# Will this change to a Trainium2 kernel pass its check?

The kernel runs 3 model parts in a row (lintf, moonenc, read2) on the 8 cores of one Trainium2 chip. It is written with Tile and Bass and kept as a source tree under src/, which a build step joins into one file. The check builds it, runs it in the instruction-level simulator with the race detector on, and compares the outputs with a reference. The source before the change passes.

## The change

~~~diff
--- a/src/lintf/merge.py
+++ b/src/lintf/merge.py
@@ -14,9 +14,10 @@
         mm.chain(pe, banks.bank(K.pairs, n)[:96, :], [(K.c.ident1[:], L.xo[:, 512 * n : 512 * n + 512])], stop=False)
 def columns(K):
     pe, act, c = K.pe, K.act, K.c
+    pe.wait_ge(K.vec, 2)
     for n in ("l.b_mup", "m.g_a0", "m.g_m0", "m.g_a1", "m.g_m1"):
         pe.wait_ge(K.ring[N[n] % RING], 16 * (N[n] // RING + 1))
-    up, gains = banks.half(K.pairs, 2)[:, :8], banks.half(K.pairs, 3)[: MC.KP, :16]
+    up, gains = banks.half(K.pairs, 6)[:, :8], banks.half(K.pairs, 7)[: MC.KP, :16]
     vectors.turn(pe, c, up, C.VEC_UP, 1, 512, 4)
     vectors.turn(pe, c, gains, MC.VEC, 4, MC.D, MC.KB).then_inc(K.vec, 1)
     act.wait_ge(K.vec, 3)
--- a/src/lintf/mix.py
+++ b/src/lintf/mix.py
@@ -1,17 +1,18 @@
 from src.common import banks, exchange, mm
 from src.common.names import AF, OP, P
 from src.lintf.project import DONE, V
-PE = {"scores": (1, 5), "k": (3, 7), "states": (4, 9), "out": (8, 10), "turned": (11, 12)}
+PE = {"k": (1, 6), "scores": (2, 7), "states": (4, 9), "out": (5, 10), "turned": (11, 12)}
 AC = {"k": (1, 4), "states": (3, 6), "turned": (7, 8)}
 TURNED_K = (range(3), range(3, 5))
 SLOTS = (range(3), range(3, 5))
-SCORES, OUT, TURNED = ((4, 6), (4, 5)), (2, 6), (3, 7)
+KTURN, SCORES, OUT, TURNED = (2, 0), ((3, 0), (4, 5)), (2, 6), (3, 7)
 def turned_k(K, g):
     pe, act, L, M = K.pe, K.act, K.l, K.lm
     tiles = TURNED_K[g]
-    out = banks.half(K.pairs, 0)
-    pe.wait_ge(M.dv1, DONE[g]["k"])
-    pe.wait_ge(*((M.ac2, AC["k"][0]) if g else (M.ac1, 18)))
+    out = banks.half(K.pairs, KTURN[g])
+    pe.wait_ge(M.dv1, DONE[1]["k"] if g else 27)
+    if g:
+        pe.wait_ge(M.dv2, 2)
     mm.turn(pe, K.c.ident, [(out[:, n * P : (n + 1) * P], L.kT[:, c * P : (c + 1) * P]) for n, c in enumerate(tiles)]).then_inc(M.pe2, 1)
     act.wait_ge(M.pe2, PE["k"][g])
     dst = L.ktok[:, tiles[0] : tiles[-1] + 1, :].rearrange("p c e -> p (c e)")
@@ -19,7 +20,8 @@
 def scores(K, g):
     pe, L, M = K.pe, K.l, K.lm
     pe.wait_ge(M.dv1, DONE[g]["q"])
-    pe.wait_ge(*((M.dv2, 2) if g else (M.ac1, V[0])))
+    if g == 0:
+        pe.wait_ge(M.ac1, 16)
     for i in range(3):
         tok = slice((3 * g + i) * P, (3 * g + i + 1) * P)
         for h in range(2):
@@ -40,8 +42,7 @@
     act.wait_ge(K.made, 11)
     pe.wait_ge(M.ac2, AC["k"][g])
     pe.wait_ge(M.ac1, V[g])
-    if g:
-        pe.wait_ge(M.ac2, AC["states"][0])
+    pe.wait_ge(*((M.ac2, AC["states"][0]) if g else (M.ac1, 18)))
     acc = banks.bank(K.pairs, 1)
     for s in slots:
         out = acc[:, (s - slots[0]) * 130 : (s - slots[0] + 1) * 130]
@@ -56,8 +57,6 @@
     pe, L, M = K.pe, K.l, K.lm
     pe.wait_ge(M.dv2, 2 * g + 2)
     pe.wait_ge(M.ac1, V[g])
-    if g == 0:
-        pe.wait_ge(K.vec, 5)
     for i in range(3 * g, 3 * g + 3):
         tok = slice(i * P, (i + 1) * P)
         out = banks.bank(K.pairs, OUT[g])[:, (i % 3) * 130 : (i % 3 + 1) * 130]
--- a/src/lintf/program.py
+++ b/src/lintf/program.py
@@ -16,46 +16,46 @@
     norm1.rows(K)
     norm1.turns(K, 0)
     norm1.columns(K)
-    spin(7, 3)
     norm1.turns(K, 1)
-    spin(7, 1)
+    merge.columns(K)
     norm1.turns(K, 2)
-    spin(7, 2)
+    spin(4, 2)
     norm1.out(K, 0, K.act, range(8))
     project.sums(K, 0, "kqv")
     project.elu_act(K, 0)
     project.elu_dve(K, 0, "k")
     for i in range(3, 6):
         norm1.turns(K, i)
-    spin(7, 2)
+    spin(7, 3)
     norm1.out(K, 1, K.dve, range(4, 8))
     norm1.out(K, 1, K.act, range(4))
     project.v_out(K, 0)
     project.elu_dve(K, 0, "q")
-    project.sums(K, 1, "kq")
-    mix.scores(K, 0)
+    def between():
+        mix.turned_k(K, 0)
+        mix.scores(K, 0)
+    project.sums(K, 1, "kq", between)
     for h in range(2):
         mix.masked(K, 0, h)
-    mix.turned_k(K, 0)
+    mix.states(K, 0)
     project.elu_act(K, 1)
     project.sums(K, 1, "v")
-    mix.states(K, 0)
     project.v_out(K, 1)
-    project.elu_dve(K, 1, "k")
-    project.elu_dve(K, 1, "q")
-    merge.columns(K)
+    mix.outputs(K, 0)
+    for s in "kq":
+        project.elu_dve(K, 1, s)
+    mix.turned_k(K, 1)
     mix.scores(K, 1)
     for h in range(2):
         mix.masked(K, 1, h)
-    mix.turned_k(K, 1)
-    mix.outputs(K, 0)
     mix.states(K, 1)
     mix.divided(K, 0)
-    spin(3, 1)
+    spin(2, 1)
     mix.outputs(K, 1)
     mix.divided(K, 1)
     mix.turned(K, 0)
     merge.residual(K)
+    spin(5, 2)
     mix.turned(K, 1)
     mix.send(K)
 def run(K):
--- a/src/lintf/project.py
+++ b/src/lintf/project.py
@@ -16,12 +16,12 @@
     ones = K.c.ones[row, :].unsqueeze(1).to_broadcast([1, 3, P])
     acc = {s: banks.bank(K.pairs, BANKS[g][s])[:, : C.HALF] for s in names}
     if g == 0:
-        pe.wait_ge(K.vec, 2)
+        pe.wait_ge(K.vec, 5)
         for s in names:
             for n in ("b_" + s, "w" + s):
                 pe.wait_ge(K.ring[N["l." + n] % RING], 16 * (N["l." + n] // RING + 1))
     else:
-        pe.wait_ge(M.dv2 if "v" in names else M.dv1, 2 if "v" in names else DONE[0]["k"])
+        pe.wait_ge(M.ac1 if "v" in names else M.dv1, V[0] if "v" in names else DONE[0]["k"])
     for s in names:
         bias = K.c.rows[row, BIAS[s] : BIAS[s] + P]
         out = acc[s].rearrange("p (i t) -> p i t", i=3)
--- a/src/order.py
+++ b/src/order.py
@@ -1,7 +1,10 @@
+EARLY = ("l.g_a", "l.b_a", "l.g_m", "l.b_m", "l.b_mup", "m.g_a0", "m.g_m0", "m.g_a1", "m.g_m1")
+FIRST = (
+    "l.x0", "l.x1", "l.x2", "l.x3", "l.b_k", "l.b_q", "l.b_v", "l.wk", "l.wq", "l.x4", "l.wv", "l.x5",
+    "l.b_o", "l.wo0", "l.wo1", "l.wu0", "l.wu1", "l.wd", "l.b_mdown", "m.b_dn",
+)
 OWN = ("l.xo", "m.cos", "m.sin")
 REST = (
-    "l.x0", "l.x1", "l.x2", "l.g_a", "l.b_a", "l.g_m", "l.b_m", "l.b_k", "l.b_q", "l.b_v", "l.wk", "l.wq", "l.x3", "l.wv", "l.x4", "l.x5",
-    "l.b_mup", "m.g_a0", "m.g_m0", "m.g_a1", "m.g_m1", "l.b_o", "l.b_mdown", "m.b_dn", "l.wo0", "l.wo1", "l.wu0", "l.wu1", "l.wd",
     ("lm", "land_mix", 16), ("lm", "out_mix", 16), "m.up0", "m.b_up0",
     ("lm", "land_h3", 16), ("lm", "out_h", 64), "r.tab0", "m.wq0", "m.wk0", "m.wv0",
     ("lm", "land_p3", 16), ("lm", "out_p", 64), "m.wo0", "r.tab1",
@@ -10,6 +13,5 @@
     ("mm", "land_qkv1", 16), ("mm", "out_qkv1", 32), "m.dn1", "r.g_m", "r.g_out", "r.tab3",
     ("mm", "land_mix1", 16), ("mm", "out_mix1", 16), "r.tab4", "r.gate", "r.up", "r.tab5", "r.wd",
 )
-_NAMES = [x for x in REST if isinstance(x, str)]
-N = {name: n for n, name in enumerate(_NAMES[:16] + list(OWN) + _NAMES[16:])}
+N = {name: n for n, name in enumerate(EARLY + FIRST + OWN + tuple(x for x in REST if isinstance(x, str)))}
 
--- a/src/schedule.py
+++ b/src/schedule.py
@@ -28,11 +28,12 @@
     K.ins = {n: {k[len(n) + 1 :]: v for k, v in ins.items() if k.startswith(n + "_")} for n in ("lintf", "moonenc", "read2")}
     return K
 def weights(K):
-    pid = K.act.partition_id()
-    own = lintf_loads.own(K.l, K.ins["lintf"], pid) | moonenc_loads.own(K.c, K.ins["moonenc"], pid)
-    stream.run(K.act, K, order.OWN, order.N, own)
     loads = lintf_loads.loads(K.l, K.c, K.ins["lintf"]) | moonenc_loads.loads(K.m, K.c, K.ins["moonenc"]) | read2_loads.loads(K.r, K.ins["read2"])
-    stream.run(K.sp, K, order.REST, order.N, loads)
+    stream.run(K.act, K, order.EARLY, order.N, loads)
+    stream.run(K.sp, K, order.FIRST, order.N, loads)
+    pid = K.sp.partition_id()
+    loads |= lintf_loads.own(K.l, K.ins["lintf"], pid) | moonenc_loads.own(K.c, K.ins["moonenc"], pid)
+    stream.run(K.sp, K, order.OWN + order.REST, order.N, loads)
 def spread_results(K, y0, y1):
     K.pool.wait_ge(K.rm.land_h2, 16)
     exchange.gather(K.pool, y0[:, :, :], K.l.y[:], K.rm.land_y0, K.rm.sent, "R p f -> S R p f")
~~~

## Review

The diff moves PE work of turned_k, scores and merge.columns onto other banks and rewrites several waits in src/lintf/mix.py. Which banks, semaphore counts and waits does that file use before the change?

~~~text
$ cat -n src/lintf/mix.py | sed -n '1,80p'
1	from src.common import banks, exchange, mm
2	from src.common.names import AF, OP, P
3	from src.lintf.project import DONE, V
4	PE = {"scores": (1, 5), "k": (3, 7), "states": (4, 9), "out": (8, 10), "turned": (11, 12)}
5	AC = {"k": (1, 4), "states": (3, 6), "turned": (7, 8)}
6	TURNED_K = (range(3), range(3, 5))
7	SLOTS = (range(3), range(3, 5))
8	SCORES, OUT, TURNED = ((4, 6), (4, 5)), (2, 6), (3, 7)
9	def turned_k(K, g):
10	    pe, act, L, M = K.pe, K.act, K.l, K.lm
11	    tiles = TURNED_K[g]
12	    out = banks.half(K.pairs, 0)
13	    pe.wait_ge(M.dv1, DONE[g]["k"])
14	    pe.wait_ge(*((M.ac2, AC["k"][0]) if g else (M.ac1, 18)))
15	    mm.turn(pe, K.c.ident, [(out[:, n * P : (n + 1) * P], L.kT[:, c * P : (c + 1) * P]) for n, c in enumerate(tiles)]).then_inc(M.pe2, 1)
16	    act.wait_ge(M.pe2, PE["k"][g])
17	    dst = L.ktok[:, tiles[0] : tiles[-1] + 1, :].rearrange("p c e -> p (c e)")
18	    act.activation(dst, out[:, : len(tiles) * P], AF.Copy).then_inc(M.ac2, 1)
19	def scores(K, g):
20	    pe, L, M = K.pe, K.l, K.lm
21	    pe.wait_ge(M.dv1, DONE[g]["q"])
22	    pe.wait_ge(*((M.dv2, 2) if g else (M.ac1, V[0])))
23	    for i in range(3):
24	        tok = slice((3 * g + i) * P, (3 * g + i + 1) * P)
25	        for h in range(2):
26	            rows = slice(64 * h, 64 * h + 64)
27	            out = banks.bank(K.pairs, SCORES[g][h])[:, i * P : (i + 1) * P]
28	            m = pe.matmul(out, L.kT[rows, tok], L.qT[rows, tok], start=True, stop=True, skip_group_check=True)
29	            if i == 2:
30	                m.then_inc(M.pe2, 1)
31	def masked(K, g, h):
32	    dve, L, M = K.dve, K.l, K.lm
33	    dve.wait_ge(M.pe2, PE["scores"][g] + h)
34	    src = banks.bank(K.pairs, SCORES[g][h])[:, : 3 * P].rearrange("p (i t) -> p i t", t=P)
35	    mask = K.c.mask[:].unsqueeze(1).to_broadcast([P, 3, P])
36	    dve.tensor_tensor(L.A[:, h, 3 * g : 3 * g + 3, :], src, mask, OP.mult).then_inc(M.dv2, 1)
37	def states(K, g):
38	    pe, act, L, M = K.pe, K.act, K.l, K.lm
39	    slots = SLOTS[g]
40	    act.wait_ge(K.made, 11)
41	    pe.wait_ge(M.ac2, AC["k"][g])
42	    pe.wait_ge(M.ac1, V[g])
43	    if g:
44	        pe.wait_ge(M.ac2, AC["states"][0])
45	    acc = banks.bank(K.pairs, 1)
46	    for s in slots:
47	        out = acc[:, (s - slots[0]) * 130 : (s - slots[0] + 1) * 130]
48	        last = mm.chain(pe, out, [(L.ktok[:, c, :], L.va[:, c].rearrange("p h e -> p (h e)")) for c in range(s + 1)])
49	    last.then_inc(M.pe2, 1)
50	    act.wait_ge(M.pe2, PE["states"][g])
51	    src = acc[:, : len(slots) * 130].rearrange("p (s e) -> p s e", e=130)
52	    for h in range(2):
53	        rows, cols = slice(64 * h, 64 * h + 64), slice(65 * h, 65 * h + 65)
54	        act.activation(L.state[rows, slots[0] : slots[-1] + 1, cols], src[rows, :, cols], AF.Copy).then_inc(M.ac2, 1)
55	def outputs(K, g):
56	    pe, L, M = K.pe, K.l, K.lm
57	    pe.wait_ge(M.dv2, 2 * g + 2)
58	    pe.wait_ge(M.ac1, V[g])
59	    if g == 0:
60	        pe.wait_ge(K.vec, 5)
61	    for i in range(3 * g, 3 * g + 3):
62	        tok = slice(i * P, (i + 1) * P)
63	        out = banks.bank(K.pairs, OUT[g])[:, (i % 3) * 130 : (i % 3 + 1) * 130]
64	        for h in range(2):
65	            last = mm.chain(pe, out[:, 65 * h : 65 * h + 65], [(L.A[:, h, i, :], L.va[:, i, h, :])], start=h == 0, stop=i == 0)
66	        if i in (1, 4):
67	            pe.wait_ge(M.ac2, AC["states"][g])
68	        if i:
69	            last = mm.chain(pe, out, [(L.qT[:, tok], L.state[:, i - 1, :])], start=False)
70	    last.then_inc(M.pe2, 1)
71	def divided(K, g):
72	    dve, L, M = K.dve, K.l, K.lm
73	    dve.wait_ge(M.pe2, PE["out"][g])
74	    tiles = slice(3 * g, 3 * g + 3)
75	    out = banks.bank(K.pairs, OUT[g])[:, :390].rearrange("p (i h e) -> p i h e", i=3, h=2)
76	    den = L.den[:, tiles, :]
77	    dve.tensor_scalar(den, out[:, :, :, 64], 1e-6, None, OP.add).then_inc(M.dv2, 1)
78	    dve.wait_ge(M.dv2, 3 * g + 5)
79	    dve.reciprocal(den, den).then_inc(M.dv2, 1)
80	    dve.wait_ge(M.dv2, 3 * g + 6)
~~~

The file fixes mix.py banks: turned_k half 0, scores 4 6 and 4 5, states bank 1, out 2 and 6, and several of its dv1 and ac1 waits lean on DONE and V from project.py, which the diff also edits. Where do project.sums, elu_act, elu_dve and v_out place their banks, in what order do they increment ac1, dv1 and pe1, and does sums take a callback named between?

~~~text
$ cat -n src/lintf/project.py | sed -n '1,80p'
1	from src.common import banks
2	from src.common.names import AF, OP, P
3	from src.common.stream import RING
4	from src.lintf import config as C
5	from src.order import N
6	BANKS = ({"q": 4, "k": 5, "v": 6}, {"q": 7, "k": 5, "v": 6})
7	SUMS = ({"k": 4, "q": 5, "v": 6}, {"k": 10, "q": 11, "v": 12})
8	RELU = ({"k": 11, "q": 12}, {"k": 20, "q": 21})
9	DONE = ({"k": 25, "q": 30}, {"k": 31, "q": 32})
10	V = (19, 24)
11	BIAS = {"q": 0, "k": P, "v": 2 * P}
12	ORDER = (range(8), (4, 0, 5, 1, 6, 2, 7, 3))
13	def sums(K, g, names, meanwhile=None):
14	    pe, L, M = K.pe, K.l, K.lm
15	    row = slice(C.ROW_QK, C.ROW_QK + 1)
16	    ones = K.c.ones[row, :].unsqueeze(1).to_broadcast([1, 3, P])
17	    acc = {s: banks.bank(K.pairs, BANKS[g][s])[:, : C.HALF] for s in names}
18	    if g == 0:
19	        pe.wait_ge(K.vec, 2)
20	        for s in names:
21	            for n in ("b_" + s, "w" + s):
22	                pe.wait_ge(K.ring[N["l." + n] % RING], 16 * (N["l." + n] // RING + 1))
23	    else:
24	        pe.wait_ge(M.dv2 if "v" in names else M.dv1, 2 if "v" in names else DONE[0]["k"])
25	    for s in names:
26	        bias = K.c.rows[row, BIAS[s] : BIAS[s] + P]
27	        out = acc[s].rearrange("p (i t) -> p i t", i=3)
28	        left, right = (K.c.ones[row, :], bias.unsqueeze(1).to_broadcast([1, 3, P])) if s == "v" else (bias, ones)
29	        pe.matmul(out, left, right, start=True, stop=False, skip_group_check=True)
30	    for n, j in enumerate(ORDER[g]):
31	        if n == 4 and meanwhile:
32	            meanwhile()
33	        if g == 0:
34	            pe.wait_ge(M.ac1, 3 + j)
35	        elif "k" in names:
36	            pe.wait_ge(M.ac1 if j < 4 else M.dv1, 15 + j if j < 4 else 22 + j)
37	        stop = n == 7
38	        for s in names:
39	            w = {"q": L.wq, "k": L.wk, "v": L.wv}[s][:, j, :]
40	            if s != "v":
41	                last = pe.matmul(acc[s], w, L.hT[:, j, g * C.HALF : (g + 1) * C.HALF], start=False, stop=stop, skip_group_check=True)
42	            else:
43	                for i in range(3):
44	                    tokens = L.hT[:, j, g * C.HALF + i * P : g * C.HALF + (i + 1) * P]
45	                    last = pe.matmul(acc[s][:, i * P : (i + 1) * P], tokens, w, start=False, stop=stop, skip_group_check=True)
46	            if stop:
47	                last.then_inc(M.pe1, 1)
48	def elu_act(K, g):
49	    act, L, M = K.act, K.l, K.lm
50	    for s in "kq":
51	        act.wait_ge(M.pe1, SUMS[g][s])
52	        if g == 1:
53	            act.wait_ge(M.dv1, DONE[0][s])
54	        src = banks.bank(K.pairs, BANKS[g][s])[:, : C.HALF]
55	        act.activation(L.e[:, "qk".index(s), :], src, AF.Relu, scale=-1.0).then_inc(M.ac1, 1)
56	    for s in "kq":
57	        e = L.e[:, "qk".index(s), :]
58	        act.wait_ge(M.ac1, RELU[g][s])
59	        act.activation(e, e, AF.Exp, scale=-1.0).then_inc(M.ac1, 1)
60	def elu_dve(K, g, s):
61	    dve, L, M = K.dve, K.l, K.lm
62	    out = (L.qT if s == "q" else L.kT)[:, g * C.HALF : (g + 1) * C.HALF]
63	    src = banks.bank(K.pairs, BANKS[g][s])[:, : C.HALF]
64	    dve.wait_ge(M.ac1, RELU[g][s] + 2)
65	    dve.scalar_tensor_tensor(out, src, 1.0, L.e[:, "qk".index(s), :], OP.add, OP.max).then_inc(M.dv1, 1)
66	def v_out(K, g):
67	    act, L, M = K.act, K.l, K.lm
68	    act.wait_ge(M.pe1, SUMS[g]["v"])
69	    act.wait_ge(K.made, 11)
70	    src = banks.bank(K.pairs, BANKS[g]["v"])[:, : C.HALF].rearrange("p (i h e) -> p i h e", i=3, h=2)
71	    act.activation(L.va[:, 3 * g : 3 * g + 3, :, 0:64], src, AF.Copy).then_inc(M.ac1, 1)
~~~

project.py shows sums taking meanwhile and calling it at n == 4, inside the open accumulation of banks 7 and 5, with dv1 counts 26 to 29 for group 1. What is the full emission order in program.py, including the residual, send and spin calls, which decides engine order for the shifted counts?

~~~text
$ cat -n src/lintf/program.py | sed -n '1,75p'
1	from src.common import banks, exchange, warm
2	from src.common.names import AF
3	from src.lintf import merge, mix, mlp, norm1, project
4	from src.moonenc import program as moonenc
5	from src.moonenc.project import tables
6	from src.read2 import fill
7	from src.read2.config import WINDOWS
8	def start(K):
9	    K.c.make(K.pool, K.made)
10	    K.pool.memset(K.l.va[:], 1.0).then_inc(K.made, 1)
11	    K.pool.memset(K.l.state[:], 0.0).then_inc(K.made, 1)
12	    exchange.credit(K.pool, K.lm.ready, K.lm.out_ready)
13	    K.c.picker(K.nc, K.made)
14	    K.pe.wait_ge(K.made, 3)
15	def heads(K, spin):
16	    norm1.rows(K)
17	    norm1.turns(K, 0)
18	    norm1.columns(K)
19	    spin(7, 3)
20	    norm1.turns(K, 1)
21	    spin(7, 1)
22	    norm1.turns(K, 2)
23	    spin(7, 2)
24	    norm1.out(K, 0, K.act, range(8))
25	    project.sums(K, 0, "kqv")
26	    project.elu_act(K, 0)
27	    project.elu_dve(K, 0, "k")
28	    for i in range(3, 6):
29	        norm1.turns(K, i)
30	    spin(7, 2)
31	    norm1.out(K, 1, K.dve, range(4, 8))
32	    norm1.out(K, 1, K.act, range(4))
33	    project.v_out(K, 0)
34	    project.elu_dve(K, 0, "q")
35	    project.sums(K, 1, "kq")
36	    mix.scores(K, 0)
37	    for h in range(2):
38	        mix.masked(K, 0, h)
39	    mix.turned_k(K, 0)
40	    project.elu_act(K, 1)
41	    project.sums(K, 1, "v")
42	    mix.states(K, 0)
43	    project.v_out(K, 1)
44	    project.elu_dve(K, 1, "k")
45	    project.elu_dve(K, 1, "q")
46	    merge.columns(K)
47	    mix.scores(K, 1)
48	    for h in range(2):
49	        mix.masked(K, 1, h)
50	    mix.turned_k(K, 1)
51	    mix.outputs(K, 0)
52	    mix.states(K, 1)
53	    mix.divided(K, 0)
54	    spin(3, 1)
55	    mix.outputs(K, 1)
56	    mix.divided(K, 1)
57	    mix.turned(K, 0)
58	    merge.residual(K)
59	    mix.turned(K, 1)
60	    mix.send(K)
61	def run(K):
62	    def spin(bank, count):
63	        warm.spin(K.pe, K.c.ident, banks.bank(K.pairs, bank), count)
64	    start(K)
65	    spin(4, 15)
66	    heads(K, spin)
67	    spin(5, 12)
68	    merge.sums(K)
69	    spin(5, 10)
70	    merge.normed(K)
71	    merge.turned(K)
72	    merge.spread(K)
73	    tables(K)
74	    moonenc.prepare(K)
75	    K.act.preload_act_table(AF.Gelu_apprx_tanh)
~~~

project.py shows group 0 of sums waiting for ac1 3 + j and group 1, when it sums k, for ac1 15 + j on blocks 0 to 3, so the shared counters start in norm1, which program.py calls in the hunk. Which banks do norm1.turns, norm1.columns and norm1.rows use, and which K.vec, ac1, dv1 and pe1 counts do they make?

~~~text
$ cat -n src/lintf/norm1.py | sed -n '1,80p'
1	from src.common import banks, mm, norm, vectors
2	from src.common.names import AF, OP
3	from src.common.stream import RING
4	from src.lintf import config as C
5	from src.order import N
6	def columns(K):
7	    pe, act, c = K.pe, K.act, K.c
8	    for n in ("g_a", "b_a", "g_m", "b_m"):
9	        pe.wait_ge(K.ring[N["l." + n] % RING], 16 * (N["l." + n] // RING + 1))
10	    psum = banks.half(K.pairs, 5)
11	    vectors.turn(pe, c, psum, C.VEC, 4, C.D, 8).then_inc(K.vec, 1)
12	    act.wait_ge(K.vec, 1)
13	    vectors.out(act, c.cols[:, :32], psum, 4, 8).then_inc(K.vec, 1)
14	def stats(K, i):
15	    dve, L, M, n = K.dve, K.l, K.lm, N[f"l.x{i}"]
16	    dve.wait_ge(K.ring[n % RING], 16 * (n // RING + 1))
17	    norm.moments(dve, L.st[:, i % 2], L.x[:, i, :], C.D).then_inc(M.dv1, 1)
18	def rows(K):
19	    dve, pool, act, L, M = K.dve, K.pool, K.act, K.l, K.lm
20	    stats(K, 0)
21	    for i in range(C.TILES):
22	        mv, mean, var, rstd = L.mv[:, i], L.mv[:, i, 0:1], L.mv[:, i, 1:2], L.rstd[:, i : i + 1]
23	        dve.wait_ge(M.dv1, max(4 * i, 1))
24	        dve.bn_aggr(mv, L.st[:, i % 2]).then_inc(M.dv1, 1)
25	        dve.wait_ge(M.dv1, 4 * i + 2)
26	        dve.tensor_scalar(var, var, C.EPS, None, OP.add).then_inc(M.dv1, 1)
27	        pool.wait_ge(M.dv1, 4 * i + 3)
28	        norm.inverse(pool, rstd, var, K.c.half[:]).then_inc(M.po1, 1)
29	        if i < 5:
30	            stats(K, i + 1)
31	        dve.wait_ge(M.po1, i + 1)
32	        if i < 2:
33	            norm.minus(dve, L.nmr[:, i : i + 1], mean, rstd).then_inc(M.dv1, 1)
34	            act.wait_ge(M.dv1, 4 * i + 5)
35	            norm.center_act(act, L.xh[:, i, :], L.x[:, i, :], L.nmr[:, i : i + 1], rstd).then_inc(M.ac1, 1)
36	        else:
37	            if i > 2:
38	                dve.wait_ge(M.pe1, i - 2)
39	            norm.center(dve, L.xh[:, i % 3, :], L.x[:, i, :], mean, rstd).then_inc(M.dv1, 1)
40	def turns(K, i):
41	    pe, L, M = K.pe, K.l, K.lm
42	    pe.wait_ge(M.ac1 if i < 2 else M.dv1, i + 1 if i < 2 else min(4 * i + 5, 24))
43	    x = L.xh[:, i % 3, :].rearrange("p (c j) -> p j c", j=8)
44	    for b in range(4):
45	        if i == 3:
46	            pe.wait_ge(M.ac1, 2 * b + 4)
47	        out = banks.half(K.pairs, b)[:, :768].rearrange("p (j i c) -> p j i c", j=2, i=3)
48	        last = mm.turn(pe, K.c.ident, [(out[:, j, i % 3, :], x[:, 2 * b + j, :]) for j in range(2)])
49	    last.then_inc(M.pe1, 1)
50	def out(K, g, engine, blocks):
51	    c, L, M = K.c.cols, K.l, K.lm
52	    engine.wait_ge(K.vec, 2)
53	    engine.wait_ge(M.pe1, 3 if g == 0 else 9)
54	    for j in blocks:
55	        src = banks.half(K.pairs, j // 2)[:, (j % 2) * C.HALF : (j % 2 + 1) * C.HALF]
56	        dst, gain, bias = L.hT[:, j, g * C.HALF : (g + 1) * C.HALF], c[:, C.G_A[j] : C.G_A[j] + 1], c[:, C.B_A[j] : C.B_A[j] + 1]
57	        if engine is K.act:
58	            engine.activation(dst, src, AF.Identity, scale=gain, bias=bias).then_inc(M.ac1, 1)
59	        else:
60	            engine.tensor_scalar(dst, src, gain, bias, OP.mult, OP.add).then_inc(M.dv1, 1)
~~~

The diff puts merge.columns before norm1.turns 2 with halves 6 and 7 and a new wait for K.vec 2, while project.py raises its wait to 5. What else does merge.py do with K.vec, the halves and the gains, and which engine raises the later counts?

~~~text
$ cat -n src/lintf/merge.py | sed -n '1,60p'
1	from src.common import banks, exchange, mm, norm, vectors
2	from src.common.names import AF, OP
3	from src.common.stream import RING
4	from src.lintf import config as C
5	from src.lintf import mix
6	from src.moonenc import config as MC
7	from src.order import N
8	def residual(K):
9	    pe, L = K.pe, K.l
10	    pe.wait_ge(K.lm.ac2, mix.AC["states"][1])
11	    for n in ("xo", "b_o"):
12	        pe.wait_ge(K.ring[N["l." + n] % RING], 16 * (N["l." + n] // RING + 1))
13	    for n in range(2):
14	        mm.chain(pe, banks.bank(K.pairs, n)[:96, :], [(K.c.ident1[:], L.xo[:, 512 * n : 512 * n + 512])], stop=False)
15	def columns(K):
16	    pe, act, c = K.pe, K.act, K.c
17	    for n in ("l.b_mup", "m.g_a0", "m.g_m0", "m.g_a1", "m.g_m1"):
18	        pe.wait_ge(K.ring[N[n] % RING], 16 * (N[n] // RING + 1))
19	    up, gains = banks.half(K.pairs, 2)[:, :8], banks.half(K.pairs, 3)[: MC.KP, :16]
20	    vectors.turn(pe, c, up, C.VEC_UP, 1, 512, 4)
21	    vectors.turn(pe, c, gains, MC.VEC, 4, MC.D, MC.KB).then_inc(K.vec, 1)
22	    act.wait_ge(K.vec, 3)
23	    vectors.out(act, c.cols[:, C.B_UP : C.B_UP + 4], up, 1, 4).then_inc(K.vec, 1)
24	    vectors.out(act, c.cols[: MC.KP, MC.GAIN : MC.GAIN + 16], gains, 4, MC.KB).then_inc(K.vec, 1)
25	def sums(K):
26	    pe, L, M = K.pe, K.l, K.lm
27	    pe.wait_ge(M.land_mix, 16)
28	    for n in ("wo0", "wo1"):
29	        pe.wait_ge(K.ring[N["l." + n] % RING], 16 * (N["l." + n] // RING + 1))
30	    for n in range(2):
31	        at = slice(512 * n, 512 * n + 512)
32	        mm.chain(pe, banks.bank(K.pairs, n)[:96, :], [(L.mixA[:, r, :], L.wo[:, r, at]) for r in range(8)], start=False).then_inc(M.pe3, 1)
33	def normed(K):
34	    dve, act, pool, L, M = K.dve, K.act, K.pool, K.l, K.lm
35	    half = [banks.bank(K.pairs, n)[:96, :] for n in range(2)]
36	    st, mv, rstd, nmr = L.st[:96, 0], L.mv[:96, 0], L.rstd[:96, 0:1], L.nmr[:96, 0:1]
37	    for n in range(2):
38	        dve.wait_ge(M.pe3, 1 + n)
39	        last = norm.moments(dve, st[:, n : n + 1], half[n], 512)
40	    last.then_inc(M.dv3, 1)
41	    dve.wait_ge(M.dv3, 1)
42	    dve.bn_aggr(mv, st).then_inc(M.dv3, 1)
43	    dve.wait_ge(M.dv3, 2)
44	    dve.tensor_scalar(mv[:, 1:2], mv[:, 1:2], C.EPS, None, OP.add).then_inc(M.dv3, 1)
45	    pool.wait_ge(M.dv3, 3)
46	    norm.inverse(pool, rstd, mv[:, 1:2], K.c.half[:96]).then_inc(M.po3, 1)
47	    dve.wait_ge(M.po3, 1)
48	    norm.minus(dve, nmr, mv[:, 0:1], rstd).then_inc(M.dv3, 1)
49	    norm.center(dve, L.xh2[:, :512], half[0], mv[:, 0:1], rstd).then_inc(M.dv3, 1)
50	    act.wait_ge(M.dv3, 4)
51	    norm.center_act(act, L.xh2[:, 512:], half[1], nmr, rstd).then_inc(M.ac3, 1)
52	def turned(K):
53	    pe, act, dve, L, M, c = K.pe, K.act, K.dve, K.l, K.lm, K.c.cols
54	    pe.wait_ge(M.dv3, 5)
55	    pe.wait_ge(M.ac3, 1)
56	    x = L.xh2[:].rearrange("p (c j) -> p j c", j=8)
57	    for n, blocks in enumerate((range(5), range(5, 8))):
58	        out = banks.half(K.pairs, 2 + n)
59	        mm.turn(pe, K.c.ident, [(out[:, (j % 5) * 96 : (j % 5 + 1) * 96], x[:, j, :]) for j in blocks]).then_inc(M.pe3, 1)
60	    dve.wait_ge(M.pe3, 3)
~~~

program.py gave the old order: masked 0 before elu_act 1. norm1.py uses halves 0 to 3 for turns and half 5 for columns, and counts K.vec 1 and 2; merge.py adds 3, 4 and 5. Which PSUM bytes do half n and bank n of banks.py map to, so that halves 2, 6 and 7 can be compared with banks 1 to 7?

~~~text
$ cat -n src/common/banks.py | sed -n '1,20p'
1	from src.common.names import BF, F32, P
2	def place(nc):
3	    return [nc.alloc_psum_tensor(f"pair{k}", [P, 2, 512], F32) for k in range(4)]
4	def bank(pairs, k):
5	    return pairs[k // 2][:, k % 2, :]
6	def half(pairs, k):
7	    return pairs[k // 2][:, k % 2, :].bitcast(BF)
~~~

banks.py showed bank k and half k to be the same 2 KiB bank k. From the diff, spin moves to bank 2 ahead of outputs 1, while OUT[0] is bank 2 and divided 0 on DVE reads its first 390 columns. Which columns of the bank does warm.spin of program.py line 63 write, and does it wait for anything?

~~~text
$ cat -n src/common/warm.py | sed -n '1,20p'
1	from src.common.names import P
2	def spin(pe, ident, bank, count):
3	    out = bank.rearrange("p (n c) -> p n c", c=P)
4	    rhs = ident[:].unsqueeze(1).to_broadcast([P, 4, P])
5	    for _ in range(count):
6	        pe.matmul(out, ident[:], rhs, start=True, stop=True)
~~~

warm.spin writes the whole bank, four blocks of P columns, with start True and no wait, so spin(2, 1) covers the 390 columns of OUT[0]. What further reads of bank 2 does divided 0 make after line 80 of mix.py, on which engine, and which dv2 counts follow that could order PE behind it?

~~~text
$ cat -n src/lintf/mix.py | sed -n '71,115p'
71	def divided(K, g):
72	    dve, L, M = K.dve, K.l, K.lm
73	    dve.wait_ge(M.pe2, PE["out"][g])
74	    tiles = slice(3 * g, 3 * g + 3)
75	    out = banks.bank(K.pairs, OUT[g])[:, :390].rearrange("p (i h e) -> p i h e", i=3, h=2)
76	    den = L.den[:, tiles, :]
77	    dve.tensor_scalar(den, out[:, :, :, 64], 1e-6, None, OP.add).then_inc(M.dv2, 1)
78	    dve.wait_ge(M.dv2, 3 * g + 5)
79	    dve.reciprocal(den, den).then_inc(M.dv2, 1)
80	    dve.wait_ge(M.dv2, 3 * g + 6)
81	    mix = L.mix[:, tiles, :].rearrange("p i (h e) -> p i h e", h=2)
82	    dve.tensor_tensor(mix, out[:, :, :, 0:64], den.unsqueeze(3).to_broadcast([P, 3, 2, 64]), OP.mult).then_inc(M.dv2, 1)
83	def turned(K, g):
84	    pe, act, L, M = K.pe, K.act, K.l, K.lm
85	    pe.wait_ge(M.dv2, 3 * g + 7)
86	    out = banks.half(K.pairs, TURNED[g])
87	    mm.turn(pe, K.c.ident, [(out[:, n * P : (n + 1) * P], L.mix[:, 3 * g + n, :]) for n in range(3)]).then_inc(M.pe2, 1)
88	    act.wait_ge(M.pe2, PE["turned"][g])
89	    dst = L.mixT[:, :, 3 * g : 3 * g + 3, :].rearrange("p s i r -> p i s r")
90	    act.activation(dst, out[:, : 3 * P].rearrange("p (i s r) -> p i s r", i=3, r=16), AF.Copy).then_inc(M.ac2, 1)
91	def send(K):
92	    pool, L, M = K.pool, K.l, K.lm
93	    pool.wait_ge(M.ready, 16)
94	    pool.wait_ge(M.ac2, AC["turned"][1])
95	    exchange.scatter(pool, L.mixA[:], L.mixT[:].rearrange("p s i r -> p s (i r)"), M.land_mix, M.out_mix, "R p S f -> S p R f")
~~~

Lines 77 and 82 of mix.py read bank 2 on DVE as dv2 5 and 7, and line 85 waits for 7 only in turned, after spin(2, 1). Left is the stream hazard of order.py and schedule.py: EARLY moves to the ACT queue. How does stream.run, in the module from which project.py line 3 imports RING, wait before it reuses a ring semaphore that spans two engines?

~~~text
$ cat -n src/common/stream.py | sed -n '1,40p'
1	RING = 16
2	def ring(tc):
3	    return [tc.alloc_semaphore(f"load{k}") for k in range(RING)]
4	def run(queue, K, names, numbers, loads):
5	    for name in names:
6	        if not isinstance(name, str):
7	            marks, semaphore, count = name
8	            queue.wait_ge(getattr(getattr(K, marks), semaphore), count)
9	            continue
10	        n = numbers[name]
11	        if n >= RING:
12	            queue.wait_ge(K.ring[n % RING], 16 * (n // RING))
13	        queue.dma_start(*loads[name]).then_inc(K.ring[n % RING], 16)
~~~

stream.py answers: RING is 16, load n from 16 on waits for load n - 16, so EARLY 0 to 8 run free on ACT and later loads follow in rising order on SP. Which other places in src use order.N, order.OWN, order.REST, K.vec, partition_id or dv2, so that no other waiter depends on the old numbering and PE's dv2 waits are listed in full?

~~~text
$ grep -rnE 'order\.|K\.vec|partition_id|\.dv2|_NAMES' src
src/schedule.py:24:    K.made, K.vec, K.end, K.end2, K.gone, K.gone2 = (tc.alloc_semaphore(n) for n in ("made", "vec", "end", "end2", "gone", "gone2"))
src/schedule.py:31:    pid = K.act.partition_id()
src/schedule.py:33:    stream.run(K.act, K, order.OWN, order.N, own)
src/schedule.py:35:    stream.run(K.sp, K, order.REST, order.N, loads)
src/order.py:13:_NAMES = [x for x in REST if isinstance(x, str)]
src/order.py:14:N = {name: n for n, name in enumerate(_NAMES[:16] + list(OWN) + _NAMES[16:])}
src/build.py:187:        order.append(name)
src/lintf/norm1.py:11:    vectors.turn(pe, c, psum, C.VEC, 4, C.D, 8).then_inc(K.vec, 1)
src/lintf/norm1.py:12:    act.wait_ge(K.vec, 1)
src/lintf/norm1.py:13:    vectors.out(act, c.cols[:, :32], psum, 4, 8).then_inc(K.vec, 1)
src/lintf/norm1.py:52:    engine.wait_ge(K.vec, 2)
src/lintf/mix.py:22:    pe.wait_ge(*((M.dv2, 2) if g else (M.ac1, V[0])))
src/lintf/mix.py:36:    dve.tensor_tensor(L.A[:, h, 3 * g : 3 * g + 3, :], src, mask, OP.mult).then_inc(M.dv2, 1)
src/lintf/mix.py:57:    pe.wait_ge(M.dv2, 2 * g + 2)
src/lintf/mix.py:60:        pe.wait_ge(K.vec, 5)
src/lintf/mix.py:77:    dve.tensor_scalar(den, out[:, :, :, 64], 1e-6, None, OP.add).then_inc(M.dv2, 1)
src/lintf/mix.py:78:    dve.wait_ge(M.dv2, 3 * g + 5)
src/lintf/mix.py:79:    dve.reciprocal(den, den).then_inc(M.dv2, 1)
src/lintf/mix.py:80:    dve.wait_ge(M.dv2, 3 * g + 6)
src/lintf/mix.py:82:    dve.tensor_tensor(mix, out[:, :, :, 0:64], den.unsqueeze(3).to_broadcast([P, 3, 2, 64]), OP.mult).then_inc(M.dv2, 1)
src/lintf/mix.py:85:    pe.wait_ge(M.dv2, 3 * g + 7)
src/lintf/mlp.py:24:        act.wait_ge(K.vec, 5)
src/lintf/project.py:19:        pe.wait_ge(K.vec, 2)
src/lintf/project.py:24:        pe.wait_ge(M.dv2 if "v" in names else M.dv1, 2 if "v" in names else DONE[0]["k"])
src/lintf/merge.py:21:    vectors.turn(pe, c, gains, MC.VEC, 4, MC.D, MC.KB).then_inc(K.vec, 1)
src/lintf/merge.py:22:    act.wait_ge(K.vec, 3)
src/lintf/merge.py:23:    vectors.out(act, c.cols[:, C.B_UP : C.B_UP + 4], up, 1, 4).then_inc(K.vec, 1)
src/lintf/merge.py:24:    vectors.out(act, c.cols[: MC.KP, MC.GAIN : MC.GAIN + 16], gains, 4, MC.KB).then_inc(K.vec, 1)
~~~

The grep shows no other reader of order.N by that prefix, one later K.vec wait for 5 at mlp.py line 24, and on PE only mix.py 22, 57, 85 and project.py 24 waiting for dv2, none for 7 before spin. In schedule.py, in what order do weights and the compute run on ACT and SP, so that EARLY or partition_id cannot block, and are the banks raw allocations?

~~~text
$ cat -n src/schedule.py | sed -n '1,75p'
1	from types import SimpleNamespace
2	from src import order
3	from src.common import banks, exchange, stream
4	from src.common.consts import Consts
5	from src.common.names import AF, BF
6	from src.lintf import loads as lintf_loads
7	from src.lintf import program as lintf
8	from src.lintf.plan import Marks as LintfMarks
9	from src.lintf.plan import Plan as LintfPlan
10	from src.moonenc import loads as moonenc_loads
11	from src.moonenc import program as moonenc
12	from src.moonenc.plan import Marks as MoonencMarks
13	from src.moonenc.plan import Plan as MoonencPlan
14	from src.read2 import fill
15	from src.read2 import loads as read2_loads
16	from src.read2 import program as read2
17	from src.read2.config import FILL
18	from src.read2.plan import Marks as Read2Marks
19	from src.read2.plan import Plan as Read2Plan
20	def setup(tc, ins):
21	    nc = tc.nc
22	    K = SimpleNamespace(tc=tc, nc=nc, pe=nc.tensor, act=nc.scalar, dve=nc.vector, pool=nc.gpsimd, sp=nc.sync)
23	    K.pairs, K.ring, K.c = banks.place(nc), stream.ring(tc), Consts(nc)
24	    K.made, K.vec, K.end, K.end2, K.gone, K.gone2 = (tc.alloc_semaphore(n) for n in ("made", "vec", "end", "end2", "gone", "gone2"))
25	    K.l, K.lm = LintfPlan(nc), LintfMarks(tc)
26	    K.m, K.mm = MoonencPlan(nc, K.l.y), MoonencMarks(tc)
27	    K.r, K.rm = Read2Plan(nc, K.m.y), Read2Marks(tc)
28	    K.ins = {n: {k[len(n) + 1 :]: v for k, v in ins.items() if k.startswith(n + "_")} for n in ("lintf", "moonenc", "read2")}
29	    return K
30	def weights(K):
31	    pid = K.act.partition_id()
32	    own = lintf_loads.own(K.l, K.ins["lintf"], pid) | moonenc_loads.own(K.c, K.ins["moonenc"], pid)
33	    stream.run(K.act, K, order.OWN, order.N, own)
34	    loads = lintf_loads.loads(K.l, K.c, K.ins["lintf"]) | moonenc_loads.loads(K.m, K.c, K.ins["moonenc"]) | read2_loads.loads(K.r, K.ins["read2"])
35	    stream.run(K.sp, K, order.REST, order.N, loads)
36	def spread_results(K, y0, y1):
37	    K.pool.wait_ge(K.rm.land_h2, 16)
38	    exchange.gather(K.pool, y0[:, :, :], K.l.y[:], K.rm.land_y0, K.rm.sent, "R p f -> S R p f")
39	    exchange.gather(K.pool, y1[:, :, :], K.m.y[:], K.rm.land_y1, K.rm.sent, "R p f -> S R p f")
40	    K.sp.wait_ge(K.rm.land_y0, 16)
41	    K.sp.wait_ge(K.rm.land_y1, 16)
42	    K.sp.sem_inc(K.gone, 1)
43	def placed(K):
44	    own = [getattr(K.r, n) for n in K.r.READOUT]
45	    found = []
46	    for plan in (K.c, K.l, K.m, K.r):
47	        for v in vars(plan).values():
48	            found += v if isinstance(v, list) else list(v.values()) if isinstance(v, dict) else [v]
49	    found = [t for t in found if hasattr(t, "alloc_name") and all(t is not o for o in own)]
50	    both = [K.c.ident, K.r.h2A, K.r.rmsA, K.r.tab, K.r.tabT, K.r.tab4, *K.pairs]
51	    results = [K.l.y, K.m.y]
52	    layers = [t[:] for t in found + K.pairs if all(t is not y for y in results)]
53	    return layers, [t[:] for t in results], [t[:] for t in own + both if t is not K.r.finA]
54	def run(tc, ins, outs):
55	    K = setup(tc, ins)
56	    nc = tc.nc
57	    y = [nc.dram_tensor(f"y{n}_all", [8, 96, width], BF) for n, width in ((0, 1024), (1, 416))]
58	    layers, results, readout_only = placed(K)
59	    with tc.tile_critical(name="layers", done={(K.end, 1): layers, (K.gone, 1): [t[:, :, :] for t in y] + results}):
60	        K.act.preload_act_table(AF.Exp)
61	        weights(K)
62	        lintf.run(K)
63	        moonenc.run(K)
64	        read2.enter(K)
65	        fill.wait_all(K, K.pool, len(FILL))
66	        K.pool.sem_inc(K.end, 1)
67	        spread_results(K, *y)
68	    for n in range(2):
69	        nc.sync.dma_start(outs[n].rearrange("(i s r) c -> s i r c", s=8, r=16), y[n][:, :, :].rearrange("s (i r) c -> s i r c", r=16))
70	    tc.no_sync_barrier()
71	    with tc.tile_critical(name="readout", done={(K.end2, 1): readout_only, (K.gone2, 1): [K.r.finA[:]]}):
72	        read2.leave(K)
73	        K.sp.wait_ge(K.rm.land_fin, 16)
74	        K.sp.sem_inc(K.gone2, 1)
75	        for n, sends in (("qkv0", 2), ("qkv1", 2), ("mix0", 1), ("mix1", 1)):
~~~

schedule.py runs all of lintf inside one tile_critical, layers, with raw PSUM pairs (a second one, readout, follows), so the hand-written waits are what orders PE and DVE on bank 2, and ACT issues EARLY unwaited. Open is merge.columns ahead of group 0: which source tile, identity and PSUM width do vectors.turn and vectors.out, named in merge.py line 1, use?

~~~text
$ cat -n src/common/vectors.py | sed -n '1,40p'
1	from src.common.names import AF
2	def turn(pe, c, psum, at, n, width, blocks):
3	    src = c.vec[at : at + n, :width].rearrange("v (p j) -> v j p", j=blocks)
4	    step = n + n % 2
5	    for j in range(blocks):
6	        out = psum[: width // blocks, j * step : j * step + n]
7	        last = pe.transpose(out, src[:, j, :], c.ident[at : at + n, at : at + n])
8	    return last
9	def out(act, cols, psum, n, blocks):
10	    step = n + n % 2
11	    src = psum[:, : blocks * step].rearrange("p (j v) -> p j v", v=step)[:, :, :n]
12	    return act.activation(cols.rearrange("p (j v) -> p j v", v=n), src, AF.Copy)
~~~

vectors.py shows turn reading c.vec and c.ident and out copying on ACT, so merge.columns uses halves 6 and 7 until K.vec 5, which group 0 of sums awaits. Where c.vec and ident are filled was not opened. The deciding question for the run: does the unguarded spin(2, 1) on PE collide with the DVE reads of divided 0 in bank 2?

## Verdict

1. The change moves banks, reorders mix and the loads, and turns spin(3, 1) into spin(2, 1).
2. Loads: stream.py 11-12 makes load n wait for n - 16; EARLY is 0 to 8 on ACT, and SP issues the rest in rising order. No block seen; loads.py and partition_id on SP were not opened, so they stay open with low weight.
3. merge.columns uses halves 6 and 7; PE waits K.vec 2, and sums 0 waits K.vec 5 after both ACT copies. That point is closed. The fill of c.vec was not read.
4. turned_k 0 in bank 2 waits dv1 27, the second DVE read there (norm1.out blocks 4 and 5). scores 0 in banks 3 and 0 waits dv1 30 and ac1 16. states 0 waits ac1 18, sums v waits ac1 19. That point is closed. The pe2 order 1 to 12 agrees with PE.
5. Bank 2 next holds outputs 0 (OUT[0] = 2). divided 0 reads it on DVE at mix.py 77 and 82, after masked 1. Before, spin wrote bank 3, which was not OUT[0]. Now warm.py 3-6 writes all 512 columns of bank 2 without a wait.
6. Between outputs 0 and the spin, PE waits for dv1 31 and 32, dv2 2, ac2 3 and 4, ac1 24. The divided reads raise dv2 to 5 and 7; PE awaits 7 only in turned. Nothing orders the spin after the reads. schedule.py 59 uses tile_critical with hand-written waits.
7. This weighs most: PE write against DVE read, a data race.

Forecast: data race.

## The check

~~~text
tile_stack_lintf_moonenc_read2.py: 41 modules, 1766 lines
E   concourse.bass_interp.WorkerRaceCondition: Worker process crashed during simulation: 1 (exit code 1), 2 (exit code 1), 3 (exit code 1), 4 (exit code 1), 5 (exit code 1), 6 (exit code 1), 7 (exit code 1), 8 (exit code 1)
E   Worker 1 raised bass_rust.PsumBankConflict: PSUM bank conflict (core 0): DVE READ(pair1) and the earlier PE WRITE(pair1) both use PSUM bank 2, partitions 0-31, and nothing orders them: the earlier instruction is PE instruction #211 and engine DVE is only synchronized with PE instructions through #201. Two engines may not access one 2048-byte PSUM bank within the same 32-partition quadrant at the same time, reads included and whether or not their bytes overlap (here partitions 0-127 on PE and 0-127 on DVE): the bank is one single-ported RAM per partition and the hardware does not arbitrate. On trn2 the NEFF runs to completion and NRT reports TRAINIUM_NC_ERROR_TYPE_PSUM_COLLISION (NRT_EXEC_COMPLETED_WITH_ERR, code 1004), a colliding read can return corrupted data and a colliding Activation or DVE write is mostly dropped; measured for every pairing of a PE write, an Activation read or write and a DVE read or write in one block, clean across quadrants and across banks. Order the two with a semaphore wait, or put them on different banks. (neuron-cc's scheduler fences such pairs, in a 
E   Prior Instruction I-777 :  PE Matmult out=[dt.float32@pair1_set:[[1024, 128], [1, 512]]] in=[dt.bfloat16@timed_kernel/c_ident_94_set:[[128, 128], [0, 4], [1, 128]], dt.bfloat16@timed_kernel/c_ident_94_set:[[128, 128], [1, 128]]] start_tensor_calc=True stop_tensor_calc=True tile_size=(128, 128) tile_position=(0, 0)  layer=timed_kernel
E   Current Instruction I-772 : DVE TensorScalarPtr wait:S[l_pe2]>=5 out=[dt.float32@timed_kernel/l_den_137_set:[[12, 128], [1, 6]]] in=[dt.float32@pair1_set+64:[[1024, 128], [65, 6]], 0.000001] op0=AluOpType.add reverse0=False op1=AluOpType.bypass reverse1=False apply_transpose=False is_tensor_scalar_addr=False is_scalar_tensor_tensor=False is_tensor_tensor_scan=False negate_second_output=False  update:S[l_dv2]++1 layer=timed_kernel
E   Prior WRITE AP: PhysicalAccessPattern(ap=[[1024, 128], [1, 512]], offset=0, dtype=dt.float32, dynamic_ap_info=None, memref='pair1', memsetref='pair1_set', shape_register=None, bass_ap=None)
E   Current READ AP: PhysicalAccessPattern(ap=[[1024, 128], [65, 6]], offset=64, dtype=dt.float32, dynamic_ap_info=None, memref='pair1', memsetref='pair1_set', shape_register=None, bass_ap=None)
E   Prior Instruction Traceback:
E     File "test_sim_stack_lintf_moonenc_read2.py", line 1161, in test_tile_stack_lintf_moonenc_read2
E       _rtest()
E     File "test_sim_stack_lintf_moonenc_read2.py", line 867, in test_tile_stack_lintf_moonenc_read2
E       _ret = tile_stack_lintf_moonenc_read2_kernel(tc, ins, outs)
E     File "src/main.py:12, in tile_stack_lintf_moonenc_read2_kernel
E       schedule__run(tc, ins, outs)
E     File "src/schedule.py:63, in schedule__run
E       lintf_program__run(K)
E     File "src/lintf/program.py:66, in lintf_program__run
E       lintf_program__heads(K, spin)
E     File "src/lintf/program.py:53, in lintf_program__heads
E       spin(2, 1)
E     File "src/lintf/program.py:63, in spin
E       common_warm__spin(K.pe, K.c.ident, common_banks__bank(K.pairs, bank), count)
E     File "src/common/warm.py:6, in common_warm__spin
E       pe.matmul(out, ident[:], rhs, start=True, stop=True)
E   Current Instruction Traceback:
E     File "test_sim_stack_lintf_moonenc_read2.py", line 1161, in test_tile_stack_lintf_moonenc_read2
E       _rtest()
E     File "test_sim_stack_lintf_moonenc_read2.py", line 867, in test_tile_stack_lintf_moonenc_read2
E       _ret = tile_stack_lintf_moonenc_read2_kernel(tc, ins, outs)
E     File "src/main.py:12, in tile_stack_lintf_moonenc_read2_kernel
E       schedule__run(tc, ins, outs)
E     File "src/schedule.py:63, in schedule__run
E       lintf_program__run(K)
E     File "src/lintf/program.py:66, in lintf_program__run
E       lintf_program__heads(K, spin)
E     File "src/lintf/program.py:52, in lintf_program__heads
E       lintf_mix__divided(K, 0)
E     File "src/lintf/mix.py:76, in lintf_mix__divided
E       dve.tensor_scalar(den, out[:, :, :, 64], 1e-6, None, common_names__OP.add).then_inc(M.dv2, 1)
E   (The other workers' errors are in this exception's `raised`, and on stderr.)
1 failed
~~~

## Finding the cause

The run answered the question: PE spin at program.py 53 and DVE divided at mix.py 76 meet unordered in PSUM bank 2. Bank 3 was read by masked 0 until dv2 1, and outputs 0 awaits dv2 2 on PE before that spin, with turned 0 the next PE writer there. Does moving the spin to bank 3 let the kernel pass?

The message names a PE matmul write of all 512 columns of PSUM bank 2 (spin(2, 1), program.py 53, warm.py 6) against the DVE tensor_scalar read of that bank in divided(K, 0), mix.py 76, with no order between them. outputs(K, 0) leaves its result in OUT[0] = 2. Then PE runs turned_k 1, scores 1 and states 1, whose waits reach dv1 32, dv2 2, ac1 24 and ac2 4. The reads of divided raise dv2 to 5 and 7, and PE waits for 7 only in turned(K, 0), later. So the spin may overwrite the bank before or during the read. The change set this off by turning spin(3, 1) into spin(2, 1). Bank 3 is free there: masked(K, 0, 0) read it with dv2 1, and outputs 0 waited for dv2 2 on PE.

~~~diff
--- a/src/lintf/program.py
+++ b/src/lintf/program.py
@@ -50,7 +50,7 @@
         mix.masked(K, 1, h)
     mix.states(K, 1)
     mix.divided(K, 0)
-    spin(2, 1)
+    spin(3, 1)
     mix.outputs(K, 1)
     mix.divided(K, 1)
     mix.turned(K, 0)
~~~

The bank conflict in bank 2 should disappear, because the spin then writes bank 3, whose scores were read before PE passed dv2 2. The other spins write banks whose last readers PE has awaited. The kernel likely passes, with outputs equal to the reference within tolerance.

~~~text
tile_stack_lintf_moonenc_read2.py: 41 modules, 1766 lines
Relative error of output 0 in the simulator: 3.095e-03
Relative error of output 1 in the simulator: 3.554e-03
Relative error of output 2 in the simulator: 9.596e-03
1 passed
~~~

## Why

In src/lintf/program.py the change turned spin(3, 1) into spin(2, 1). The matmul in src/common/warm.py writes all 512 columns of the bank without a wait, while outputs 0 has left its result in bank 2 (OUT[0]) for divided 0 on DVE. Those reads raise dv2 to 5 and 7; PE first waits for 7 in turned 0, after the spin. The failing run stopped with PsumBankConflict inside WorkerRaceCondition, naming the spin's PE write and divided's DVE read in bank 2. Restoring spin(3, 1), with the rest of the change kept, passed.

The spin between states 1 and outputs 1 held in bank 3, whose last reader PE had already awaited in outputs 0 (K.vec 5 before the change, dv2 2 in the passing version), and failed in bank 2, whose DVE reader PE had not awaited.

Read before the verdict: src/lintf/mix.py:1-80, src/lintf/project.py:1-80, src/lintf/program.py:1-75, src/lintf/norm1.py:1-80, src/lintf/merge.py:1-60, src/common/banks.py:1-20, src/common/warm.py:1-20, src/lintf/mix.py:71-115, src/common/stream.py:1-40, src/schedule.py:1-75, src/common/vectors.py:1-40.
